# Will this change to a Trainium2 kernel pass its check?

The kernel runs 3 model parts in a row (gptneo, yuan, nllbd) on the 8 cores of one Trainium2 chip. It is written with Tile and Bass and kept as a source tree under src/, which a build step joins into one file. The check builds it, runs it in the instruction-level simulator with the race detector on, and compares the outputs with a reference. The source before the change passes.

## The change

~~~diff
--- a/src/schedule.py
+++ b/src/schedule.py
@@ -61,7 +61,7 @@
     env.warm.spin(50)
     small = yuan("small")
     own, gath = own_gath = neo_hand.settle(env, neo, got, second, parts)
-    cached.turn(11)
+    cached.turn(9)
     rstd = yuan_project.scale(env, gath, small)
     raw_qk = yuan_project.queries_keys(env, gath, qkv)
     held = rope.tiles(yuan)
~~~

## Review

The change lowers the argument of cached.turn from 11 to 9 in src/schedule.py; nothing printed so far shows what turn does. Where is turn defined, and which other lines of src/ call it or name cached?

~~~text
$ grep -rnE '\bturn\(|cached\b' src
src/gptneo/norm.py:16:def turn(env, place, table, xn):
src/nllbd/memory.py:4:def turn(env, place, tiles, i, memT):
src/nllbd/attend.py:5:def turn(env, place, name, in_, bias, bank, engine):
src/nllbd/hidden.py:4:def turn(env, place, held, bias):
src/schedule.py:49:    first.turn(halves=False)
src/schedule.py:50:    hT = neo_norm.turn(env, neo, first, xn)
src/schedule.py:53:    cached = keys.Keys(env, yuan)
src/schedule.py:56:    second.turn()
src/schedule.py:64:    cached.turn(11)
src/schedule.py:69:    cached.begin(2)
src/schedule.py:71:    cached.keep()
src/schedule.py:74:    by_head = cached.by_head
src/schedule.py:77:        cached.turn()
src/schedule.py:91:    spread, pz = soft.turn(env, copies), yuan("pz")
src/schedule.py:123:    qT = attend.turn(env, nllbd, "qT_a", held[:, 0, :], bias[:, 0:1], 5, "dve")
src/schedule.py:124:    kT = attend.turn(env, nllbd, "kT_a", held[:, 1, :], bias[:, 1:2], 6, "act")
src/schedule.py:133:        memory.turn(env, nllbd, tiles, i, memT)
src/schedule.py:145:    qT = attend.turn(env, nllbd, "qT_c", held[:, 0, :], bias[:, 0:1], 4, "dve")
src/schedule.py:166:    hidT = hidden.turn(env, nllbd, held, bias)
src/common/vectors.py:24:    def turn(self, halves=True):
src/yuan/soft.py:29:def turn(env, copies):
src/yuan/keys.py:43:    def turn(self, n=1):
~~~

The grep places the method at src/yuan/keys.py line 43, with default n=1, and shows cached used in src/schedule.py lines 53 to 77. What does Keys.turn do for each count, and which tiles, banks and engines does it use?

~~~text
$ cat -n src/yuan/keys.py | sed -n '1,80p'
1	from src.common import evac
2	from src.common.kinds import BF16, P
3	from src.common.section import Ring
4	from src.yuan.config import HEADS, KEY_PIECES, PAST, POSITIONS, STAGES
5	from src.yuan.weights import load_keys
6	HALF = POSITIONS // 2
7	SETS = 3
8	class Keys:
9	    def __init__(self, env, place, ahead=STAGES):
10	        self.env, self.place = env, place
11	        self.stages = [load_keys(env, place, g) for g in range(ahead)]
12	        self.by_head, self.begun, self.open = [], 0, []
13	        self.turning = Ring(env, "turn", ("first", "second"), SETS)
14	        self.keeping = Ring(env, "keep", ("dve", "act"), SETS)
15	    def begin(self, n=1):
16	        env = self.env
17	        for _ in range(min(n, KEY_PIECES - self.begun)):
18	            g = self.begun
19	            self.begun += 1
20	            stage = self.stages[g]
21	            if g % (KEY_PIECES // HEADS) == 0:
22	                self.by_head.append(self.place(f"keys{len(self.by_head)}"))
23	            banks = [env.arena.bank(f"yuan_turn{g}_{i}", 4 + g % 2 * 2 + i, [P, HALF, P], BF16) for i in range(2)]
24	            guard, sems = self.turning.section({("first", 1): [banks[0]], ("second", 1): [banks[1], stage, env.consts.eye]})
25	            with guard:
26	                for i, role in enumerate(("first", "second")):
27	                    for k in range(HALF):
28	                        last = env.nc.tensor.transpose(banks[i][:, k, :], stage[:, i * HALF + k, :], env.consts.eye[:])
29	                    last.then_inc(sems[role], 1)
30	            self.open.append((g, banks, self.by_head[-1]))
31	            if len(self.stages) < KEY_PIECES:
32	                self.stages.append(load_keys(env, self.place, len(self.stages)))
33	    def keep(self):
34	        nc = self.env.nc
35	        for g, banks, keys in self.open:
36	            guard, sems = self.keeping.section({("dve", 1): [banks[0], keys], ("act", 1): [banks[1], keys]})
37	            with guard:
38	                for i, engine in enumerate(("dve", "act")):
39	                    first = g * POSITIONS % PAST + i * HALF
40	                    copied = evac.copy(nc, engine, keys[:, :, first : first + HALF], banks[i][:].rearrange("p s b -> p b s"))
41	                    copied.then_inc(sems[engine], 1)
42	        self.open = []
43	    def turn(self, n=1):
44	        for _ in range(min(n, KEY_PIECES - self.begun)):
45	            self.begin()
46	            self.keep()
~~~

In which order do turn, begin, keep and by_head run, and how many times does the loop around line 77 call turn?

~~~text
$ cat -n src/schedule.py | sed -n '30,109p'
30	        with tc.manual_schedule(engines=ALL):
31	            layers(env)
32	def layers(env):
33	    nc = env.nc
34	    neo, yuan, nllbd = (Placer(env.arena, name, plan) for name, plan in (("neo", NEO), ("yuan", YUAN), ("nllbd", NLLBD)))
35	    x = neo("x")
36	    env.stream.load(x, (x[:], env.ins["gptneo_x"][:, :]))
37	    first, second = Table(env, "first", 0, 5), Table(env, "second", 1024, 5)
38	    first.add("gptneo_g_m", "gptneo_b_m", "gptneo_b_up")
39	    second.add("gptneo_b_down", "yuan_g_a", "yuan_cos", "yuan_sin")
40	    for block in COLUMNS:
41	        second.add(f"nllbd_g_{block}", f"nllbd_b_{block}", *(f"nllbd_{b}" for b in BIASES[block]))
42	    second.add("nllbd_b_ck", "nllbd_b_cv", "nllbd_b_o", "nllbd_b_co", "nllbd_b_down")
43	    first.load()
44	    ups, downs = neo_weights.load_up(env, neo), neo_weights.load_down(env, neo, second.as_load())
45	    qkv = yuan_weights.load_qkv(env, yuan)
46	    env.consts, env.warm = Consts(env), Warm(env)
47	    pid = nc.gpsimd.partition_id()
48	    xn = neo_norm.scales(env, neo, x)
49	    first.turn(halves=False)
50	    hT = neo_norm.turn(env, neo, first, xn)
51	    env.consts.later(env)
52	    hidT = neo_up.run(env, neo, first, hT, ups)
53	    cached = keys.Keys(env, yuan)
54	    part = neo_down.run(env, neo, hidT, downs)
55	    got = neo_hand.scatter(env, neo, part)
56	    second.turn()
57	    parts = neo_hand.own_parts(env, neo, x, second, pid)
58	    trig = rope.angles(env, yuan, second)
59	    output_bias = weights.residual_biases(env, nllbd, second)
60	    yuan_project.fold_gain(env, second, qkv, 0, 16)
61	    env.warm.spin(50)
62	    small = yuan("small")
63	    own, gath = own_gath = neo_hand.settle(env, neo, got, second, parts)
64	    cached.turn(11)
65	    rstd = yuan_project.scale(env, gath, small)
66	    raw_qk = yuan_project.queries_keys(env, gath, qkv)
67	    held = rope.tiles(yuan)
68	    q = rope.rotate(env, held, raw_qk, rstd, trig, 0)
69	    cached.begin(2)
70	    qT = rope.turn_queries(env, yuan, q)
71	    cached.keep()
72	    k = rope.rotate(env, held, raw_qk, rstd, trig, 1)
73	    raw, kept, p, copies = scores.banks(env), yuan("scores"), yuan("p"), yuan("copies")
74	    by_head = cached.by_head
75	    for i in range(4):
76	        scores.head(env, raw, by_head[0], qT, 0, i * P // 4, (i + 1) * P // 4)
77	        cached.turn()
78	    wo = yuan_weights.load_out(env, yuan)
79	    vals = [yuan_weights.load_values(env, yuan, g) for g in range(PIECES)]
80	    tiles = {}
81	    weights.load(env, nllbd, tiles, "w_a", "wo")
82	    own_scores = soft.own_scores(env, yuan, q, k, small)
83	    scores.keep(env, kept, raw, 0)
84	    scores.head(env, raw, by_head[1], qT, 1, 0, P // 4)
85	    soft.head(env, p, copies, scores.by_sequence(env, kept, 0), own_scores, small, 0)
86	    scores.head(env, raw, by_head[1], qT, 1, P // 4, P)
87	    scores.keep(env, kept, raw, 1)
88	    soft.head(env, p, copies, scores.by_sequence(env, kept, 1), own_scores, small, 1)
89	    raw_v = yuan_project.values_bank(env)
90	    yuan_project.values(env, raw_v, gath, qkv, 0, 10)
91	    spread, pz = soft.turn(env, copies), yuan("pz")
92	    yuan_project.values(env, raw_v, gath, qkv, 10, 16)
93	    v_new = yuan_project.new_values(env, yuan, raw_v, rstd)
94	    soft.spread(env, pz, spread, 0, OCTS // 4)
95	    diag = soft.diagonal(env, yuan, small)
96	    soft.spread(env, pz, spread, OCTS // 4, OCTS)
97	    mix = values.bank(env)
98	    for g in range(PIECES):
99	        values.piece(env, mix, vals[g], pz, g)
100	        if g == 0:
101	            values.new_position(env, mix, v_new, diag)
102	    mixT = values.finish(env, yuan, mix)
103	    part = yuan_hand.project(env, yuan, mixT, wo, 0)
104	    got = yuan_hand.scatter(env, yuan, part, 0)
105	    mid = center.gains(env, nllbd, second, tiles, "a")
106	    part = yuan_hand.project(env, yuan, mixT, wo, 1)
107	    fold = lambda block, mid: (center.means(env, nllbd, mid, block), center.biases(env, nllbd, second, tiles, block))
108	    mean, bias = fold("a", mid)
109	    mine = yuan("own")
~~~

Keys.turn runs begin and keep once per piece, capped by KEY_PIECES; the schedule asks for 11, then 2, then one in each of four passes, 17 before and 15 now. What does src/yuan/config.py set for KEY_PIECES, HEADS, POSITIONS, PAST and STAGES?

~~~text
$ cat -n src/yuan/config.py | sed -n '1,30p'
1	from src.common.kinds import CORES, P
2	D = 2048
3	KD = D // P
4	HEADS = 16 // CORES
5	E = 128
6	HE = HEADS * E
7	PAST = 128
8	EPS = 1e-6
9	SCALE = 0.088388348
10	C8 = ("core_a", "core_b", "hbm")
11	SHARDS = {
12	    "yuan_w_q": (None, C8),
13	    "yuan_w_k": (None, C8),
14	    "yuan_w_v": (None, C8),
15	    "yuan_k_past": (None, C8, None, None),
16	    "yuan_v_past": (None, C8, None, None),
17	    "yuan_w_o": (C8, None),
18	}
19	POSITIONS = 16
20	KEY_PIECES = HEADS * PAST // POSITIONS
21	STAGES = 8
22	PASSING, SHORT = 7, 1024
23	RUN = 8
24	SEQUENCES = 4
25	BLOCKS = SEQUENCES * HEADS
26	ROWS = P // BLOCKS
27	OCTS = P // SEQUENCES
28	PIECE = 2
29	PIECES = OCTS // PIECE
30	QKV_PIECE = 4
~~~

Line 20 of src/yuan/config.py makes KEY_PIECES HEADS times 128 over 16, and HEADS is 16 over CORES, whose value the lines printed so far do not show. Where is CORES set in src/?

~~~text
$ grep -rnE '\bCORES\b' src
src/gptneo/config.py:1:from src.common.kinds import CORES, P
src/gptneo/config.py:3:UNITS = 8192 // CORES
src/gptneo/hand.py:5:from src.common.kinds import ACT, BF16, CORES, P
src/gptneo/hand.py:12:        at = table.at["gptneo_b_down"] + h * CORES
src/gptneo/hand.py:13:        copy(out=xown[:, h, :], in_=x[:, bass.ds(pid * P + h * P * CORES, P)])
src/gptneo/hand.py:43:        turned = env.arena.bank(f"neo_out{h}", 6 + h, [P, CORES, P], BF16)
src/gptneo/hand.py:44:        for r in range(CORES):
src/gptneo/plan.py:2:from src.common.kinds import BF16, CORES, FP32, P
src/gptneo/plan.py:7:    "part": ([P, CORES, OWN], BF16, "act", 14 * KB),
src/gptneo/plan.py:8:    "got": ([P, CORES, OWN], BF16, "act", 18 * KB),
src/gptneo/plan.py:14:    "gath": ([P, CORES, 129], FP32, "act", 26 * KB + 512),
src/gptneo/plan.py:15:    "whole": ([P, 2, CORES, P], BF16, "act", 30 * KB + 640),
src/nllbd/config.py:1:from src.common.kinds import CORES, P
src/nllbd/config.py:4:HEADS = 16 // CORES
src/nllbd/config.py:9:UNITS = 4096 // CORES
src/nllbd/project.py:3:from src.common.kinds import CORES, P
src/nllbd/project.py:13:        for r in range(CORES):
src/nllbd/project.py:14:            env.nc.tensor.matmul(out[:], lhsT=stream_block(gath, r), rhs=mid[:, r, i * n : (i + 1) * n], start=r == 0, stop=r == CORES - 1)
src/nllbd/plan.py:2:from src.common.kinds import BF16, CORES, FP32, P
src/nllbd/plan.py:35:    "every": ([P, CORES, P], BF16, "qkv", 20 * KB),
src/nllbd/plan.py:39:    PLAN[f"part_{b}"] = ([P, CORES, P], BF16, "qkv", at)
src/nllbd/plan.py:40:    PLAN[f"got_{b}"] = ([P, CORES, P], BF16, "qkv", at + 2048)
src/nllbd/plan.py:41:    PLAN[f"gath_{b}"] = ([P, CORES, 70], FP32, "qkv", at + 4096)
src/nllbd/center.py:2:from src.common.kinds import ALU, CORES, P
src/nllbd/center.py:6:    for r in range(CORES):
src/nllbd/center.py:13:    for r in range(CORES):
src/nllbd/center.py:14:        env.nc.tensor.matmul(raw[:], lhsT=env.consts.ones[:], rhs=scaled[:, r, :], start=r == 0, stop=r == CORES - 1)
src/nllbd/center.py:23:        for r in range(CORES):
src/nllbd/center.py:24:            nc.tensor.matmul(raw[:, i : i + 1], lhsT=tiles[f"w_{block}"][:, r, i * P : (i + 1) * P], rhs=table.col16(f"nllbd_b_{block}", r), start=i == 0 and r == 0, stop=r == CORES - 1, skip_group_check=True)
src/common/kinds.py:9:CORES = 8
src/common/handoff.py:1:from src.common.kinds import ALU, BF16, CORES, P
src/common/handoff.py:3:    pairs = [(env.consts.eye[:], got[:, r, :]) for r in range(CORES)] + [(lhs, rhs) for lhs, rhs in extra]
src/common/handoff.py:7:    pairs = [(got[:, r, :], env.consts.eye[:]) for r in range(CORES)] + [(lhs, rhs) for lhs, rhs in extra]
src/common/exchange.py:1:from src.common.kinds import CORES
src/common/exchange.py:2:EVERYONE = [list(range(CORES))]
src/yuan/config.py:1:from src.common.kinds import CORES, P
src/yuan/config.py:4:HEADS = 16 // CORES
src/yuan/hand.py:3:from src.common.kinds import BF16, CORES, P
src/yuan/hand.py:38:    turned = env.arena.bank("yuan_out", 7, [P, CORES, P], BF16)
src/yuan/hand.py:39:    for r in range(CORES):
(52 lines in all)
~~~

CORES is 8, so HEADS is 2 and KEY_PIECES is 2 times 128 over 16, or 16; the new counts 9, 2 and 4 reach 15, leaving piece 15. The schedule hands by_head[1] to scores.head for columns 0 to 128, so the reads of the second keys tile are decided in that function. Where is scores.head defined, and where else is the name scores used?

~~~text
$ grep -rnE 'def head|def keep|def by_sequence|def banks|scores\.' src
src/nllbd/attend.py:11:def banks(env, block, n):
src/schedule.py:73:    raw, kept, p, copies = scores.banks(env), yuan("scores"), yuan("p"), yuan("copies")
src/schedule.py:76:        scores.head(env, raw, by_head[0], qT, 0, i * P // 4, (i + 1) * P // 4)
src/schedule.py:83:    scores.keep(env, kept, raw, 0)
src/schedule.py:84:    scores.head(env, raw, by_head[1], qT, 1, 0, P // 4)
src/schedule.py:85:    soft.head(env, p, copies, scores.by_sequence(env, kept, 0), own_scores, small, 0)
src/schedule.py:86:    scores.head(env, raw, by_head[1], qT, 1, P // 4, P)
src/schedule.py:87:    scores.keep(env, kept, raw, 1)
src/schedule.py:88:    soft.head(env, p, copies, scores.by_sequence(env, kept, 1), own_scores, small, 1)
src/yuan/soft.py:10:def head(env, p, copies, scores, own, small, h):
src/yuan/scores.py:4:def banks(env):
src/yuan/scores.py:6:def head(env, raw, keys, qT, h, first=0, last=P):
src/yuan/scores.py:9:def keep(env, kept, raw, h):
src/yuan/scores.py:11:def by_sequence(env, kept, h):
src/yuan/keys.py:33:    def keep(self):
~~~

scores.head is at src/yuan/scores.py line 6. Which slots of the keys tile does it read?

~~~text
$ cat -n src/yuan/scores.py | sed -n '1,30p'
1	from src.common import evac
2	from src.common.kinds import P
3	from src.yuan.config import HEADS
4	def banks(env):
5	    return [env.arena.bank(f"yuan_raw{h}", 2 + h, [P, P]) for h in range(HEADS)]
6	def head(env, raw, keys, qT, h, first=0, last=P):
7	    for b in range(first, last):
8	        env.nc.tensor.matmul(raw[h][:, b : b + 1], lhsT=keys[:, b, :], rhs=qT[:, b, h : h + 1], start=True, stop=True, skip_group_check=True)
9	def keep(env, kept, raw, h):
10	    evac.copy(env.nc, "act" if h else "dve", kept[:, h, :], raw[h][:])
11	def by_sequence(env, kept, h):
12	    out = env.arena.bank(f"yuan_by_row{h}", h, [P, P])
13	    env.nc.tensor.transpose(out[:], kept[:, h, :], env.consts.eye32[:])
14	    return out
~~~

Piece 15 of keys1 would stay unwritten, so the outcome depends on what the simulator does with such bytes. Where do the libraries speak of uninitialised or unwritten memory?

~~~text
$ grep -rnE '[Uu]ninit|unwritten|never written|not written|before (it|they) (is|are|was|were) written' lib/concourse
(library or docs, not printed)
~~~

scores.head reads every position of keys[:, b, :] per column as lhsT, and the grep pointed to lib/concourse/bass_interp_rust.pyi lines 453 to 465 for an option checking such reads. What does that stub say the check covers and what is its default?

~~~text
$ cat -n lib/concourse/bass_interp_rust.pyi | sed -n '440,480p'
(library or docs, not printed)
~~~

Which other banks share 4 to 7 with the yuan_turn banks, whose piece numbers move by two?

~~~text
$ grep -rnE '\.bank\(' src
src/gptneo/down.py:8:    banks = [env.arena.bank(f"neo_y{n}", 2 + n, [P, 4, P]) for n in range(BANKS)]
src/gptneo/norm.py:20:        turned = env.arena.bank(f"neo_turned{i}", 6 + i, [P, 8, P], BF16)
src/gptneo/hand.py:24:    total = env.arena.bank("neo_total", 0, [P, HALVES, P])
src/gptneo/hand.py:25:    turned = [env.arena.bank(f"neo_own_turned{h}", 1 + h, [P, P]) for h in range(HALVES)]
src/gptneo/hand.py:43:        turned = env.arena.bank(f"neo_out{h}", 6 + h, [P, CORES, P], BF16)
src/gptneo/up.py:8:    banks = [env.arena.bank(f"neo_pre{i}", i, [P, PER_BANK, P], FP32) for i in range(KU // PER_BANK)]
src/nllbd/hand.py:14:        y = env.arena.bank(f"nllbd_y_{block}{n}", n, [P, 4, P])
src/nllbd/hand.py:27:    total = env.arena.bank(f"nllbd_total_{block}", 2, [P, P])
src/nllbd/hand.py:31:    turned = env.arena.bank(f"nllbd_own_{block}", 3, [P, P])
src/nllbd/hand.py:38:    total = env.arena.bank("nllbd_total_m", 2, [P, P])
src/nllbd/project.py:11:    outs = [env.arena.bank(f"nllbd_proj_{block}{i}", bank, [P, n]) for i, bank in enumerate(banks)]
src/nllbd/memory.py:5:    turned = env.arena.bank(f"nllbd_mem{i}", 6 + i % 2, [P, KD, P], BF16)
src/nllbd/memory.py:11:    raw = env.arena.bank("nllbd_kc", 6, [HE, SOURCE])
src/nllbd/memory.py:18:    raw = env.arena.bank("nllbd_vc", 7, [P, SB, HE])
src/nllbd/weights.py:9:    raw = env.arena.bank("nllbd_res", 5, [P, 3, P])
src/nllbd/prepare.py:14:    banks = [env.arena.bank(f"nllbd_lift_{block}{i}", 6 + i, [P, n]) for i in range(2)]
src/nllbd/attend.py:6:    turned = env.arena.bank(f"nllbd_{name}_turned", bank, [P, P], BF16)
src/nllbd/attend.py:12:    return [env.arena.bank(f"nllbd_scores_{block}{h}", 2 + h, [P, n]) for h in range(HEADS)]
src/nllbd/attend.py:37:    mix = env.arena.bank(f"nllbd_mix_{block}", 5, [HE, P])
src/nllbd/attend.py:39:        turned = env.arena.bank(f"nllbd_pT_{block}{h}", 4 - 4 * h, [P, blocks, P], BF16)
src/nllbd/hidden.py:8:        turned = env.arena.bank(f"nllbd_hid{i}", 2 + i, [P, KU // 2, P], BF16)
src/nllbd/center.py:12:    raw = env.arena.bank(f"nllbd_mean_{block}", 6, [P, n])
src/nllbd/center.py:21:    raw = env.arena.bank(f"nllbd_bias_{block}", 7, [P, n])
src/schedule.py:97:    mix = values.bank(env)
src/common/warm.py:11:        out = self.env.arena.bank(f"warm{self.count}", bank, [P, WIDTH])
src/common/vectors.py:26:        turned = self.env.arena.bank(f"{self.name}_turned", self.bank, [P, P], BF16)
src/yuan/soft.py:30:    turned = env.arena.bank("yuan_p_turned", 4, [P, RUN, P], BF16)
src/yuan/hand.py:10:        y = env.arena.bank(f"yuan_y{half}{n}", n, [P, 4, P])
src/yuan/hand.py:21:    total = env.arena.bank(f"yuan_total{half}", 2, [P, P])
src/yuan/hand.py:27:    turned = env.arena.bank("yuan_own_turned", 3, [P, P])
src/yuan/hand.py:38:    turned = env.arena.bank("yuan_out", 7, [P, CORES, P], BF16)
src/yuan/values.py:5:    return env.arena.bank("yuan_mix", 5, [P, P, HEADS])
src/yuan/project.py:17:    out = env.arena.bank("yuan_qk", 0, [P, 4, 2, 64])
src/yuan/project.py:23:    return env.arena.bank("yuan_v", 6, [P, HE])
src/yuan/rope.py:7:    raw = env.arena.bank("yuan_angles", 4, [P, 2, 64])
src/yuan/rope.py:29:    turned = env.arena.bank("yuan_q_turned", 1, [P, HEADS, P], BF16)
src/yuan/scores.py:5:    return [env.arena.bank(f"yuan_raw{h}", 2 + h, [P, P]) for h in range(HEADS)]
src/yuan/scores.py:12:    out = env.arena.bank(f"yuan_by_row{h}", h, [P, P])
src/yuan/keys.py:23:            banks = [env.arena.bank(f"yuan_turn{g}_{i}", 4 + g % 2 * 2 + i, [P, HALF, P], BF16) for i in range(2)]
~~~

The stub names an option on uninitialised reads. Which lines of src/ set pools, manual order or the simulator flags?

~~~text
$ grep -rnE 'pool\(|tile\.|manual_schedule|reuse_waits|simul' src
src/schedule.py:27:    with tc.sbuf_pool(name="arena", bufs=1) as sbuf, tc.psum_pool(name="banks", bufs=1) as psum:
src/schedule.py:30:        with tc.manual_schedule(engines=ALL):
~~~

The lists show the pool lines and banks 4 to 7; yuan_qk, yuan_q_turned and yuan_raw sit in banks 0 to 3, so the moved pieces do not meet them. src/schedule.py line 27 shows no simulator flag. The check's own flag was not read. Does the changed kernel stop at the read of keys1?

## Verdict

1. src/schedule.py line 64 asks for 9 pieces instead of 11. Line 69 adds 2 and lines 75 to 77 add 4. CORES is 8, so HEADS is 2 and KEY_PIECES is 2 * 128 / 16 = 16.
2. Before, 11 + 2 + 4 = 17, which the min in src/yuan/keys.py caps at 16. Now 9 + 2 + 4 = 15, so piece 15 is never begun or kept.
3. Keys.keep writes slots g * 16 % 128 onward: piece 15 covers slots 112 to 127 of keys1, which now have no writer. src/yuan/scores.py line 8 reads keys[:, b, :], all 128 slots, for each column of head 1 (schedule lines 84 and 86).
4. Head 0 needs pieces 0 to 7; 9 + 2 = 11 cover them.
5. Begin 0 to 7 still appends stages 8 to 15, so the load order is unchanged.
6. Banks 4 to 7 alternate by parity; 9 and 11 are both odd, so the banks are the same.
7. Heaviest risk: the read of keys1. The read check raises by default on unwritten bytes or another tensor's. The setting the check uses was not read and stays open; likely default. Result: bad read.

Forecast: bad read.

## The check

~~~text
tile_stack_gptneo_yuan_nllbd.py: 42 modules, 1297 lines
E   concourse.bass_interp.WorkerFailure: Worker process crashed during simulation: 1 (exit code 1), 2 (exit code 1), 3 (exit code 1), 4 (exit code 1), 5 (exit code 1), 6 (exit code 1), 7 (exit code 1), 8 (exit code 1)
E   Worker 1 raised RuntimeError: Attempt to read data for sbuf tensor yuan_keys1_999 (id: 99) accessed memory that's partially uninitialized [len(self.mem_ids) = 195]
E   caused by RuntimeError: in instruction I-3784: OpDebugInfo(OpDebugInfoData { op_name: None, tensorizer_id: None, filename: Some("tile_stack_gptneo_yuan_nllbd.py"), lineno: Some(1012), bass_funcname: Some("yuan_scores__head"), kernel_name: Some("test_tile_stack_gptneo_yuan_nllbd:timed_kernel"), 
E   (The other workers' errors are in this exception's `raised`, and on stderr.)
1 failed
~~~

## Finding the cause

The output answers yes: the run stopped in yuan_scores__head on tile yuan_keys1 with memory partially uninitialized. This patch leaves the early count at 9 and lets each of the four passes turn up to two pieces, capped by KEY_PIECES. Does the check then pass with all 16 pieces kept before head 1 is scored?

The message names SBUF tensor yuan_keys1, partially uninitialized, read in yuan_scores__head. src/yuan/scores.py line 8 reads keys[:, b, :], all 128 slots, and src/schedule.py lines 84 and 86 pass by_head[1]. Keys.keep in src/yuan/keys.py lines 39 and 40 fills 16 slots per piece, and KEY_PIECES is 16, eight per head. The change of src/schedule.py line 64 from 11 to 9 leaves 9 + 2 + 4 * 1 = 15 pieces, where 11 + 2 + 4 reached the cap of 16. Piece 15, slots 112 to 127 of keys1 (15 * 16 % 128 = 112), was therefore loaded into stage15 but never transposed and copied, and the matmul met its bytes unwritten.

~~~diff
--- a/src/schedule.py
+++ b/src/schedule.py
@@ -74,7 +74,7 @@
     by_head = cached.by_head
     for i in range(4):
         scores.head(env, raw, by_head[0], qT, 0, i * P // 4, (i + 1) * P // 4)
-        cached.turn()
+        cached.turn(2)
     wo = yuan_weights.load_out(env, yuan)
     vals = [yuan_weights.load_values(env, yuan, g) for g in range(PIECES)]
     tiles = {}
~~~

The check likely passes. After 9 + 2 = 11 pieces the four passes add 2, 2, 1 and 0, so piece 15 is kept before line 84 reads keys1. Each turn keeps its banks before the next begin, so pieces two apart should be able to share banks 4 to 7.

~~~text
tile_stack_gptneo_yuan_nllbd.py: 42 modules, 1297 lines
Relative error of output 0 in the simulator: 2.730e-03
Relative error of output 1 in the simulator: 4.072e-03
Relative error of output 2 in the simulator: 7.029e-03
1 passed
~~~

## Why

The change lowers the early count in src/schedule.py line 64 from 11 to 9, so with begin(2) and four single turns Keys transposes and keeps 15 of the 16 pieces. In src/yuan/keys.py piece 15 is loaded into self.stages but never transposed or kept, so slots 112 to 127 of the keys1 tile get no write. scores.head reads all slots of that tile as lhsT, and the run stopped there: yuan_keys1 partially uninitialized in yuan_scores__head. The message does not name the slots, but with the 9 left in place, cached.turn(2) in the loop brought the total to 16 and the check passed.

In these runs, the counts of cached.turn and cached.begin that reached all 16 pieces ahead of the scoring of head 1 held, and the counts that ended at 15 failed.

Read before the verdict: src/yuan/keys.py:1-80, src/schedule.py:30-109, src/yuan/config.py:1-30, src/yuan/scores.py:1-30, lib/concourse/bass_interp_rust.pyi:440-480.
